# Will this change to a Trainium2 kernel pass its check?

The kernel runs 4 model parts in a row (lintf, samvit, mingru, tinystar) on the 8 cores of one Trainium2 chip. It is written with Tile and Bass and kept as a source tree under src/, which a build step joins into one file. The check builds it, runs it in the instruction-level simulator with the race detector on, and compares the outputs with a reference. The source before the change passes.

## The change

~~~diff
--- a/src/common/exchange.py
+++ b/src/common/exchange.py
@@ -5,7 +5,7 @@
 POOL = mybir.EngineType.Pool
 BUFFERS = {
     "state": ("lin_parts",),
-    "kv": ("sam_k", "sam_v"),
+    "window": ("sam_other",),
     "hidden_in": ("sam_hh",),
     "sums": ("sam_recv",),
     "normed": ("min_h",),
--- a/src/common/project.py
+++ b/src/common/project.py
@@ -1,11 +1,11 @@
 from src.common import mm, vectors
 from src.common.arena import bank
 from src.common.kit import P
-def project(k, s, b, w, x, kts, mts, n, bias, residual=None, ready=None, late=False):
-    out = bank(k, b, [P, mts, n])
-    mms = [vectors.bias_mm(k, out[:, m, :], bias, m, n) for m in range(mts)]
-    rest = [(out[:, m, :], *residual(m)) for m in range(mts)] if residual else []
-    product = list(mm.features(lambda m: out[:, m, :], w, x, range(kts), range(mts), ready))
+def project(k, s, b, w, x, kts, mts, n, bias, residual=None, ready=None, late=False, first=0):
+    out, ms = bank(k, b, [P, mts, n]), range(first, first + mts)
+    mms = [vectors.bias_mm(k, out[:, m - first, :], bias, m, n) for m in ms]
+    rest = [(out[:, m - first, :], *residual(m)) for m in ms] if residual else []
+    product = list(mm.features(lambda m: out[:, m - first, :], w, x, range(kts), ms, ready))
     return out, mm.chain(s.pe, mms + (product + rest if late else rest + product))
 def split_sum(k, s, tag, out, b, after):
     m = s.act.copy(k.t[f"{tag}_x2b"][:], out, after=after)
--- a/src/samvit/attention.py
+++ b/src/samvit/attention.py
@@ -9,7 +9,7 @@
     at = slice(PER * g, PER * g + PER)
     out = bank(k, plan.S[g], [P, PER, P])
     mms = [(out[:, i, :], k.t["sam_rev"][:], pb[:, PER * g + i]) for i in range(PER)]
-    mms += [(out[:, i, :], q[:, PER * g + i, :], keys[:, :, PER * g + i, :]) for i in range(PER)]
+    mms += [(out[:, i, :], q[:, PER * g + i, :], keys[:, PER * g + i, :]) for i in range(PER)]
     m = mm.chain(s.pe, mms)
     m = s.dve.tensor_reduce(mx[:, at], out, X, OP.max, negate=True, after=[m])
     for i in range(PER):
--- a/src/samvit/loads.py
+++ b/src/samvit/loads.py
@@ -1,6 +1,6 @@
 from src.common.stream import cols, rows
 def loads(ins):
-    for w in "kvq":
+    for w in "qkv":
         yield [("sam_w" + w, cols(ins["samvit_w_" + w]))]
     yield [("sam_wo", cols(ins["samvit_w_o"]))]
     for i in range(2):
--- a/src/samvit/plan.py
+++ b/src/samvit/plan.py
@@ -3,8 +3,7 @@
     ("const", "sam_rev", [P, P], BF),
     ("odd", "sam_pb", [P, 6, 2, 64], BF),
     ("odd", "sam_h", [P, 6, 64], BF),
-    ("recv", "sam_k", [P, 2, 6, 64], BF),
-    ("recv", "sam_v", [P, 768], BF),
+    ("recv", "sam_other", [P, 6, 64], BF),
     ("odd", "sam_q", [P, 6, P], BF),
     ("odd", "sam_mx", [P, 6], F32),
     ("odd", "sam_p", [P, 6, P], BF),
@@ -16,22 +15,25 @@
     ("odd", "sam_send", [P, 6, 64], BF, "sam_mix"),
     ("odd", "sam_x2", [P, 6, 64], F32),
     ("odd", "sam_a_c", [P, 4, 64], F32, "sam_x2"),
+    ("odd", "sam_all", [P, 6, P], BF, "sam_x2"),
     ("odd", "sam_x2b", [P, 6, 64], BF),
     ("odd", "sam_a_sq", [P, 4, 64], BF, "sam_x2b"),
     ("odd", "sam_sq", [P, 6, 64], BF),
+    ("odd", "sam_y", [P, 6, 64], BF),
+    ("odd", "sam_v", [P, 768], BF, "sam_sq"),
     ("odd", "sam_c", [P, 6, 64], F32),
     ("odd", "sam_a_t", [P, 6, 64], F32, "sam_c"),
     ("odd", "sam_own", [P, 6, 64], F32, "sam_c"),
+    ("odd", "sam_k", [P, 6, P], BF, "sam_c"),
     ("odd", "sam_rstd", [P, 64], F32),
     ("odd", "sam_a_rstd", [P, 64], F32, "sam_rstd"),
-    ("odd", "min_xt", [P, 4, 320], BF, "sam_x2"),
+    ("odd", "min_xt", [P, 4, 320], BF, "sam_p"),
     ("recv", "sam_hh", [P, 2, 6, 64], BF),
     ("recv", "sam_recv", [P, 6, 64], BF),
-    ("odd", "sam_y", [P, 6, 64], BF),
     ("odd", "sam_rows", [64, 768], BF, "sam_q"),
-    ("odd", "lin_rows0", [64, 512], BF, "sam_pt"),
+    ("odd", "lin_rows0", [64, 512], BF, "sam_rinv"),
 ]
-NORM_A, K, V, Q = (4, 5), 6, (7, 4), 5
+NORM_A, Q, K, V = (4, 5), 5, (6, 7), (4, 3)
 S, PT, DEN, MIX = (6, 7), (4, 5), 0, 1
 OUT, NORM_M = 2, (3, 0)
 MLP, ROWS = (4, 5, 6, 7, 1), 2
--- a/src/samvit/project_in.py
+++ b/src/samvit/project_in.py
@@ -5,21 +5,26 @@
 from src.samvit.config import EPS, FOLD, KT, N, SCALE, WIDTH
 def normed(k, s):
     y, h = k.t["lin_y1"], k.t["sam_h"]
-    norm.feature_norm(k, s, "sam_a", y[:], y[:], h, FOLD, WIDTH, EPS, "samvit_g_a", "samvit_b_a", plan.NORM_A, (None, None), idle=(3, 5, plan.K))
+    norm.feature_norm(k, s, "sam_a", y[:], y[:], h, FOLD, WIDTH, EPS, "samvit_g_a", "samvit_b_a", plan.NORM_A, (None, None), idle=(3, 5, plan.K[0]))
     s.holds(y, h, *(k.t["sam_a_" + n] for n in ("sq", "c", "t", "rstd")), k.t["ones"], k.t[EPS], k.t["cols_samvit"])
+def own_half(k, s):
+    s.pool.tensor_copy(k.t["sam_all"][:, :, 0:N], k.t["sam_h"][:])
+    s.holds(k.t["sam_h"], k.t["sam_all"])
 def keys_values(k, s):
-    h, k_all, v_all, wv = k.t["sam_h"], k.t["sam_k"], k.t["sam_v"], k.w["sam_wv"]
-    out, m = project.project(k, s, plan.K, mm.column_blocks([k.w["sam_wk"]], KT), lambda kt: h[:, kt, :], KT, KT, N, "samvit_b_k")
-    s.act.copy(k_all[:, 0], out, after=[m], last=[k.banks[plan.K]])
-    marks = []
+    h, keys, v, wv = k.t["sam_all"], k.t["sam_k"], k.t["sam_v"], k.w["sam_wv"]
+    ready = s.dve.tensor_copy(h[:, :, N:P], k.t["sam_other"][:])
+    for g in range(2):
+        at = slice(3 * g, 3 * g + 3)
+        w = mm.column_blocks([k.w["sam_wk"]], KT)
+        out, m = project.project(k, s, plan.K[g], w, lambda kt: h[:, kt, :], KT, 3, P, "samvit_b_k", ready=lambda kt: [ready], first=3 * g)
+        s.act.copy(keys[:, at, :], out, after=[m], last=[k.banks[plan.K[g]]])
     for g in range(2):
         b, at = plan.V[g], slice(g * 384, g * 384 + 384)
-        out = bank(k, b, [N, 384])
-        mms = [vectors.bias_row_mm(k, out[:, c * P : (c + 1) * P], "samvit_b_v", 3 * g + c, N) for c in range(3)]
+        out = bank(k, b, [P, 384])
+        mms = [vectors.bias_row_mm(k, out[:, c * P : (c + 1) * P], "samvit_b_v", 3 * g + c, P) for c in range(3)]
         m = mm.chain(s.pe, mms + [(out, h[:, kt, :], wv[:, kt, at]) for kt in range(KT)])
-        marks.append((s.dve.tensor_copy, s.act.copy)[g](v_all[0:N, at], out, after=[m]))
-    s.holds(h, k_all, v_all, k.t["ident"], k.t["vec_samvit"], k.slot_of["sam_wk"], k.slot_of["sam_wv"], *(k.banks[b] for b in plan.V))
-    return marks
+        (s.dve.tensor_copy, s.act.copy)[g](v[:, at], out, after=[m], last=[k.banks[b]])
+    s.holds(h, keys, v, k.t["sam_other"], k.t["ident"], k.t["vec_samvit"], k.slot_of["sam_wk"], k.slot_of["sam_wv"])
 def queries(k, s):
     h, q = k.t["sam_h"], k.t["sam_q"]
     out, m = project.project(k, s, plan.Q, mm.column_blocks([k.w["sam_wq"]], KT), lambda kt: h[:, kt, :], KT, KT, N, "samvit_b_q")
--- a/src/schedule.py
+++ b/src/schedule.py
@@ -87,17 +87,18 @@
 def samvit(k, take):
     with section(k, "sam_norm") as s:
         project_in.normed(k, s)
-    with section(k, "sam_kv") as s:
-        project_in.keys_values(k, s)
-    exchange.pair_swap(k, "kv", [(k.t["sam_k"][:, 1], k.t["sam_k"][:, 0]), (k.t["sam_v"][64:128, :], k.t["sam_v"][0:64, :])])
+    exchange.pair_swap(k, "window", [(k.t["sam_other"][:], k.t["sam_h"][:])])
     take(4)
     with section(k, "sam_q") as s:
+        project_in.own_half(k, s)
         project_in.queries(k, s)
         rows.to_rows(k, s, k.t["lin_y1"], k.t["lin_rows1"][:], lin_plan.REST[1]["rows"])
         s.holds(k.t["lin_rows1"], k.t["lin_y1"])
     outputs.send(k, "y0", 1)
     vectors.load(k, "tinystar", k.pool)
     first_half_mixed(k)
+    with section(k, "sam_kv") as s:
+        project_in.keys_values(k, s)
     with section(k, "sam_attention") as s:
         sam_second.attend(k, s, sam_attention.run(k, s))
     exchange.pair_swap(k, "hidden_in", [(k.t["sam_hh"][:, 1], k.t["sam_hh"][:, 0])])
~~~

## Review

The diff moves the pair exchange from keys and values to sam_h and adds, moves and aliases several tiles in src/samvit/plan.py. Which tiles, parents and pools stand in that plan before the change?

~~~text
$ cat -n src/samvit/plan.py | sed -n '1,60p'
1	from src.common.kit import BF, F32, P
2	TENSORS = [
3	    ("const", "sam_rev", [P, P], BF),
4	    ("odd", "sam_pb", [P, 6, 2, 64], BF),
5	    ("odd", "sam_h", [P, 6, 64], BF),
6	    ("recv", "sam_k", [P, 2, 6, 64], BF),
7	    ("recv", "sam_v", [P, 768], BF),
8	    ("odd", "sam_q", [P, 6, P], BF),
9	    ("odd", "sam_mx", [P, 6], F32),
10	    ("odd", "sam_p", [P, 6, P], BF),
11	    ("odd", "sam_pt", [P, 6, P], BF),
12	    ("odd", "sam_hid", [P, 12, P], BF, "sam_p"),
13	    ("odd", "sam_rinv", [P, 6, 64], F32),
14	    ("odd", "sam_t", [P, 6, 64], F32, "sam_rinv"),
15	    ("odd", "sam_mix", [P, 6, 64], BF),
16	    ("odd", "sam_send", [P, 6, 64], BF, "sam_mix"),
17	    ("odd", "sam_x2", [P, 6, 64], F32),
18	    ("odd", "sam_a_c", [P, 4, 64], F32, "sam_x2"),
19	    ("odd", "sam_x2b", [P, 6, 64], BF),
20	    ("odd", "sam_a_sq", [P, 4, 64], BF, "sam_x2b"),
21	    ("odd", "sam_sq", [P, 6, 64], BF),
22	    ("odd", "sam_c", [P, 6, 64], F32),
23	    ("odd", "sam_a_t", [P, 6, 64], F32, "sam_c"),
24	    ("odd", "sam_own", [P, 6, 64], F32, "sam_c"),
25	    ("odd", "sam_rstd", [P, 64], F32),
26	    ("odd", "sam_a_rstd", [P, 64], F32, "sam_rstd"),
27	    ("odd", "min_xt", [P, 4, 320], BF, "sam_x2"),
28	    ("recv", "sam_hh", [P, 2, 6, 64], BF),
29	    ("recv", "sam_recv", [P, 6, 64], BF),
30	    ("odd", "sam_y", [P, 6, 64], BF),
31	    ("odd", "sam_rows", [64, 768], BF, "sam_q"),
32	    ("odd", "lin_rows0", [64, 512], BF, "sam_pt"),
33	]
34	NORM_A, K, V, Q = (4, 5), 6, (7, 4), 5
35	S, PT, DEN, MIX = (6, 7), (4, 5), 0, 1
36	OUT, NORM_M = 2, (3, 0)
37	MLP, ROWS = (4, 5, 6, 7, 1), 2
~~~

The plan shows "odd" and "recv" tiles, some with a fifth field naming another tile; min_xt has 4 x 320 x 2 = 2560 bytes, more than the 1536 of sam_x2 or sam_p. How does src/common/exchange.py order the pair swap and its buffers?

~~~text
$ cat -n src/common/exchange.py | sed -n '1,80p'
1	from contextlib import contextmanager
2	from concourse import mybir
3	from concourse.replica_groups import get_hbm_peer
4	from src.common.plan import GROUPS
5	POOL = mybir.EngineType.Pool
6	BUFFERS = {
7	    "state": ("lin_parts",),
8	    "kv": ("sam_k", "sam_v"),
9	    "hidden_in": ("sam_hh",),
10	    "sums": ("sam_recv",),
11	    "normed": ("min_h",),
12	    "x": ("min_x",),
13	    "z": ("min_z",),
14	    "step": ("tin_hh",),
15	    "step_sums": ("tin_parts",),
16	    "y3": ("tin_rows",),
17	}
18	@contextmanager
19	def opened(k, gathers):
20	    outs = [k.t[n][:] for names in BUFFERS.values() for n in names] + [g[:, :] for g in gathers.values()]
21	    names = [*BUFFERS, *gathers]
22	    with k.tc.collective(replica_groups=GROUPS, sems=len(names), shared_outs=outs) as cc:
23	        k.cc, k.cc_sem = cc, dict(zip(names, cc.sems))
24	        yield
25	def all_gather(k, name, dst, src, pattern):
26	    inc = k.cc.remote_dma_broadcast_einops(dst, src, remote_sem=k.cc_sem[name], repeat=pattern)
27	    k.cc.wait_inc(k.cc_sem[name], inc, acquire=[dst])
28	def all_to_all(k, name, dst, src, pattern):
29	    inc = k.cc.remote_dma_broadcast_einops(dst, src, remote_sem=k.cc_sem[name], rearrange=pattern)
30	    k.cc.wait_inc(k.cc_sem[name], inc, acquire=[dst])
31	def pair_swap(k, name, moves):
32	    sem = k.cc_sem[name]
33	    for arm in k.tc.SwitchCoreId([POOL], n=128):
34	        to = get_hbm_peer(arm.pa)
35	        for dst, src in moves:
36	            k.cc.remote_dma(dst, src, remote_sem=sem, pid=to.peer_pid, routing_id=to.peer_routing_id, dma_engine_mask=to.peer_dma_mask)
37	    k.cc.wait_inc(sem, 16 * len(moves), acquire=[dst for dst, _ in moves])
~~~

pair_swap sends over the pool queue with one semaphore. The plan did not show how offsets are derived from the fifth field. Which order of sections and exchanges does src/schedule.py set up to the samvit stage?

~~~text
$ cat -n src/schedule.py | sed -n '1,80p'
1	from contextlib import ExitStack
2	from src import outputs, setup
3	from src.common import arena, consts, exchange, rows, tables, vectors
4	from src.common.kit import Kit
5	from src.common.ring import Ring
6	from src.common.section import section
7	from src.common.stream import Stream
8	from src.lintf import loads as lin_loads
9	from src.lintf import mix, norm_in, query, state
10	from src.lintf import plan as lin_plan
11	from src.lintf import second as lin_second
12	from src.mingru import gates, own, stats
13	from src.mingru import loads as min_loads
14	from src.mingru import plan as min_plan
15	from src.mingru import second as min_second
16	from src.samvit import attention as sam_attention
17	from src.samvit import bias as sam_bias
18	from src.samvit import loads as sam_loads
19	from src.samvit import plan as sam_plan
20	from src.samvit import project_in
21	from src.samvit import second as sam_second
22	from src.tinystar import attention as tin_attention
23	from src.tinystar import keys as tin_keys
24	from src.tinystar import loads as tin_loads
25	from src.tinystar import plan as tin_plan
26	from src.tinystar import queries
27	from src.tinystar import second as tin_second
28	SLOTS = 16
29	FLAT = "p a b -> p (a b)"
30	ORDER = [*range(16), 0, 6, 7, 8, 9, 10, 11, 12, 13, 1, 2]
31	PLANS = (consts.PLAN, vectors.PLAN, lin_plan.TENSORS, sam_plan.TENSORS, min_plan.TENSORS, tin_plan.TENSORS)
32	def run(tc, ins, outs):
33	    with ExitStack() as es:
34	        k = Kit(tc, ins, outs)
35	        es.enter_context(arena.placed(k, PLANS, SLOTS, min_plan.APART))
36	        k.gathers = outputs.gathers(k)
37	        es.enter_context(exchange.opened(k, k.gathers))
38	        es.enter_context(tc.manual_schedule())
39	        groups = [*lin_loads.loads(ins), *sam_loads.loads(ins), *min_loads.loads(ins), *tin_loads.loads(ins)]
40	        groups[16:16] = [tin_loads.past(ins, "k"), tin_loads.past(ins, "v")]
41	        take = Stream(k, groups, ORDER).take
42	        pid = setup.first(k, take)
43	        take(3)
44	        sam_bias.load(k, k.sp, pid)
45	        setup.zeros(k)
46	        lintf(k, take)
47	        samvit(k, take)
48	        mingru(k, take)
49	        tinystar(k, take)
50	def lintf(k, take):
51	    with section(k, "lin_in") as s:
52	        state.run(k, s, norm_in.run(k, s, norm_in.stats(k, s)))
53	    exchange.all_gather(k, "state", k.t["lin_parts"][:], k.t["lin_part"][:].rearrange(FLAT), "R p c -> S p R c")
54	    take(6, sent="lin_part")
55	    vectors.load(k, "samvit", k.pool)
56	    vectors.load(k, "mingru", k.pool)
57	    with section(k, "lin_q") as s:
58	        query.run(k, s)
59	    with section(k, "cols_lintf") as s:
60	        vectors.columns(k, s, "lintf", 2)
61	    with section(k, "lin_attend1") as s:
62	        x2 = lin_second.output(k, s, 1, mix.mixed(k, s, 1, mix.state(k, s)))
63	        ready = lin_second.normed(k, s, 1, *x2)
64	        tables.use(k, "gelu")
65	        ring = Ring(*lin_plan.REST[1]["ring"])
66	        lin_second.down(k, s, ring, 1, x2[0], lin_second.up(k, s, ring, ready))
67	    tables.use(k, "ln_exp")
68	    with section(k, "cols_samvit") as s:
69	        vectors.columns(k, s, "samvit", 3)
70	def first_half_mixed(k):
71	    with section(k, "lin_mixed0") as s:
72	        mix.mixed(k, s, 0)
73	def first_half_output(k):
74	    with section(k, "lin_output0") as s:
75	        lin_second.output(k, s, 0, None)
76	def first_half_norm(k):
77	    with section(k, "lin_norm0") as s:
78	        lin_second.normed(k, s, 0, None, None)
79	def first_half_mlp(k):
80	    with section(k, "lin_mlp0") as s:
~~~

Which sections follow the samvit norm in src/schedule.py, and where do take(4) and first_half_mixed stand?

~~~text
$ cat -n src/schedule.py | sed -n '81,160p'
81	        ring = Ring(*lin_plan.REST[0]["ring"])
82	        marks = lin_second.up(k, s, ring)
83	        tables.use(k, "ln_exp")
84	        m = lin_second.down(k, s, ring, 0, None, marks)
85	        rows.to_rows(k, s, k.t["lin_y0"], k.t["lin_rows0"][:], lin_plan.REST[0]["rows"], [m])
86	        s.holds(k.t["lin_rows0"])
87	def samvit(k, take):
88	    with section(k, "sam_norm") as s:
89	        project_in.normed(k, s)
90	    with section(k, "sam_kv") as s:
91	        project_in.keys_values(k, s)
92	    exchange.pair_swap(k, "kv", [(k.t["sam_k"][:, 1], k.t["sam_k"][:, 0]), (k.t["sam_v"][64:128, :], k.t["sam_v"][0:64, :])])
93	    take(4)
94	    with section(k, "sam_q") as s:
95	        project_in.queries(k, s)
96	        rows.to_rows(k, s, k.t["lin_y1"], k.t["lin_rows1"][:], lin_plan.REST[1]["rows"])
97	        s.holds(k.t["lin_rows1"], k.t["lin_y1"])
98	    outputs.send(k, "y0", 1)
99	    vectors.load(k, "tinystar", k.pool)
100	    first_half_mixed(k)
101	    with section(k, "sam_attention") as s:
102	        sam_second.attend(k, s, sam_attention.run(k, s))
103	    exchange.pair_swap(k, "hidden_in", [(k.t["sam_hh"][:, 1], k.t["sam_hh"][:, 0])])
104	    take(6)
105	    first_half_output(k)
106	    tables.use(k, "gelu")
107	    with section(k, "sam_mlp") as s:
108	        sam_second.mlp(k, s)
109	    exchange.pair_swap(k, "sums", [(k.t["sam_recv"][:], k.t["sam_send"][:])])
110	    with section(k, "tin_pair_keys") as s:
111	        tin_keys.pair_keys(k, s)
112	    tables.use(k, "ln_exp")
113	    with section(k, "min_cols") as s:
114	        vectors.columns(k, s, "mingru", 0)
115	    with section(k, "min_gain") as s:
116	        stats.fold_gain(k, s)
117	def mingru(k, take):
118	    with section(k, "sam_finish") as s:
119	        stats.normed(k, s, sam_second.finish(k, s, 4))
120	    exchange.all_gather(k, "normed", k.t["min_h"][:], k.t["min_sh"][:].rearrange(FLAT), "R p c -> S p R c")
121	    exchange.all_gather(k, "x", k.t["min_x"][:], k.t["sam_y"][:, 0:4, :].rearrange(FLAT), "R p c -> S p R c")
122	    take(1, arrived="min_h")
123	    first_half_norm(k)
124	    tables.use(k, "silu")
125	    with section(k, "sam_rows") as s:
126	        rows.to_rows(k, s, k.t["sam_y"], k.t["sam_rows"][:], sam_plan.ROWS)
127	        s.holds(k.t["sam_y"], k.t["sam_rows"], k.t["ident"])
128	    with section(k, "tin_cols") as s:
129	        vectors.columns(k, s, "tinystar", 1)
130	    with section(k, "tin_turn") as s:
131	        tin_keys.turn(k, s, range(6))
132	    with section(k, "min_gates") as s:
133	        gates.run(k, s)
134	    tables.use(k, "gelu")
135	    exchange.all_to_all(k, "z", k.t["min_z"][:], k.t["min_zs"][:].rearrange(FLAT), "R p (S c) -> S p R c")
136	    take(4, sent="min_zs")
137	    with section(k, "min_own") as s:
138	        own.run(k, s)
139	    first_half_mlp(k)
140	    outputs.send(k, "y1")
141	    outputs.send(k, "y0", 0)
142	    with section(k, "tin_pair_values") as s:
143	        tin_keys.pair_values(k, s)
144	    take(2)
145	    outputs.store(k, "y1")
146	    outputs.store(k, "y0")
147	    with section(k, "min_attend") as s:
148	        min_second.attend(k, s)
149	    with section(k, "min_mlp") as s:
150	        min_second.mlp(k, s)
151	    tables.use(k, "ln_exp")
152	def tinystar(k, take):
153	    with section(k, "tin_attention") as s:
154	        ready = queries.normed(k, s)
155	        q = queries.spread_heads(k, s, ready)
156	        mk, mv = queries.new_key_value(k, s)
157	        p = tin_attention.probabilities(k, s, tin_attention.maxima(k, s, q, mk))
158	        tin_second.attend(k, s, tin_attention.values(k, s, p, mv))
159	    tables.use(k, "gelu")
160	    exchange.all_gather(k, "step", k.t["tin_hh"][:], k.t["tin_hn"][:].rearrange(FLAT), "R p c -> S p R c")
~~~

The schedule puts take(4) after the pair swap. How does src/common/arena.py place aliased tiles and hand out banks?

~~~text
$ cat -n src/common/arena.py | sed -n '1,80p'
1	from contextlib import contextmanager
2	from src.common.kit import BF, F32, P
3	PRIVATE = ("const", "recv", "keys")
4	SHARED = ("even", "odd")
5	SLOT = 4608
6	def size_of(shape, dtype):
7	    n = 4 if dtype == F32 else 2
8	    for s in shape[1:]:
9	        n *= s
10	    return (n + 31) // 32 * 32
11	def layout(plans, slots):
12	    end = {r: 0 for r in PRIVATE + SHARED}
13	    spots = {}
14	    for plan in plans:
15	        at = {r: end[r] if r in PRIVATE else 0 for r in end}
16	        for region, name, shape, dtype, *over in plan:
17	            assert name not in spots, name
18	            if over:
19	                spots[name] = spots[over[0]]
20	                continue
21	            spots[name] = (region, at[region])
22	            at[region] += size_of(shape, dtype)
23	        for r in end:
24	            end[r] = max(end[r], at[r])
25	    base, total = {}, slots * SLOT * 2
26	    for r in PRIVATE + SHARED:
27	        base[r], total = total, total + end[r]
28	    return {name: base[region] + at for name, (region, at) in spots.items()}, total
29	def check_apart(plans, spots, apart):
30	    size = {name: size_of(shape, dtype) for plan in plans for _, name, shape, dtype, *_ in plan}
31	    for ones, others in apart:
32	        for a in ones:
33	            for b in others:
34	                assert spots[a] + size[a] <= spots[b] or spots[b] + size[b] <= spots[a], (a, b)
35	@contextmanager
36	def placed(k, plans, slots, apart=()):
37	    nc = k.nc
38	    spots, total = layout(plans, slots)
39	    check_apart(plans, spots, apart)
40	    with nc.sbuf_tensor("arena", [P, total // 2], BF) as arena:
41	        base = nc.lookup_mloc(arena).addr
42	        for plan in plans:
43	            for _, name, shape, dtype, *_ in plan:
44	                k.t[name] = nc.alloc_sbuf_tensor_at(name, list(shape), dtype, offset=base + spots[name])
45	        k.slots = [nc.alloc_sbuf_tensor_at(f"slot{i}", [P, SLOT], BF, offset=base + i * SLOT * 2) for i in range(slots)]
46	        k.banks = [nc.alloc_psum_tensor(f"bank{i}", [P, 512], F32) for i in range(8)]
47	        yield
48	def bank(k, i, shape, dtype=F32, base=0):
49	    n = 1
50	    for s in shape[1:]:
51	        n *= s
52	    ap = k.banks[i][:, :]
53	    if dtype == BF:
54	        ap = ap.bitcast(BF)
55	    ap = ap[base : base + shape[0], 0:n]
56	    if len(shape) == 3:
57	        ap = ap.rearrange("p (a b) -> p a b", a=shape[1])
58	    return ap
~~~

With arena.py offsets, sam_all takes odd bytes 9248 to 10784, sam_v 11552 to 13088, sam_k 13088 to 14624. The hazards are exchange order, banks and aliases. Memory hazards hang on how Tile learns of accesses under a manual schedule. What does a section in src/common/section.py hold and wait for?

~~~text
$ cat -n src/common/section.py | sed -n '1,80p'
1	from contextlib import contextmanager
2	NAMES = ("pe", "act", "dve", "pool")
3	class Lane:
4	    def __init__(self, name, engine, sem, done):
5	        self.engine, self.sem, self.done, self.n, self.passed = engine, sem, done, 0, {}
6	        self.serial = name == "pool"
7	    def wait(self, *marks):
8	        for lane, n in filter(None, marks):
9	            if self.passed.get(id(lane), 0) < n:
10	                self.engine.wait_ge(lane.sem, n)
11	                self.passed[id(lane)] = n
12	    def count(self, inst, last=()):
13	        inst.then_inc(self.sem, 1)
14	        self.n += 1
15	        if last:
16	            self.done.setdefault((self.sem, self.n), []).extend(t[:] for t in last)
17	        return self, self.n
18	    def __getattr__(self, name):
19	        call = getattr(self.engine, name)
20	        def counted(*args, after=(), last=(), **kw):
21	            self.wait(*after, (self, self.n) if self.serial else None)
22	            return self.count(call(*args, **kw), last)
23	        return counted
24	class Section:
25	    def __init__(self, k):
26	        self.done, self.held = {}, []
27	        self.lanes = [Lane(n, getattr(k, n), k.sems[n], self.done) for n in NAMES]
28	        self.pe, self.act, self.dve, self.pool = self.lanes
29	    def holds(self, *tensors):
30	        self.held += [t[:] for t in tensors]
31	    def close(self):
32	        for lane in self.lanes:
33	            if lane.n:
34	                self.done.setdefault((lane.sem, lane.n), []).extend(self.held)
35	@contextmanager
36	def section(k, name):
37	    s = Section(k)
38	    with k.tc.tile_critical(name=name, done=s.done):
39	        yield s
40	        s.close()
~~~

Attention consumes the keys, whose tile changes from [P, 2, 6, 64] to [P, 6, P], and the values, whose tile keeps its shape. How does src/samvit/attention.py index keys, values and the bias?

~~~text
$ cat -n src/samvit/attention.py | sed -n '1,60p'
1	from src.common import mm, softmax
2	from src.common.arena import bank
3	from src.common.kit import ACT, BF, OP, P, X
4	from src.samvit import plan
5	from src.samvit.config import KT, N
6	PER = 3
7	def scores(k, s, g):
8	    q, keys, pb, mx, p = (k.t["sam_" + n] for n in ("q", "k", "pb", "mx", "p"))
9	    at = slice(PER * g, PER * g + PER)
10	    out = bank(k, plan.S[g], [P, PER, P])
11	    mms = [(out[:, i, :], k.t["sam_rev"][:], pb[:, PER * g + i]) for i in range(PER)]
12	    mms += [(out[:, i, :], q[:, PER * g + i, :], keys[:, :, PER * g + i, :]) for i in range(PER)]
13	    m = mm.chain(s.pe, mms)
14	    m = s.dve.tensor_reduce(mx[:, at], out, X, OP.max, negate=True, after=[m])
15	    for i in range(PER):
16	        j = PER * g + i
17	        m = s.act.activation(p[:, j, :], out[:, i, :], ACT.Exp, bias=mx[:, j : j + 1], after=[m], last=[k.banks[plan.S[g]]] if i == PER - 1 else ())
18	    return m
19	def flipped(k, s, g, ready, copy):
20	    p, pt = k.t["sam_p"], k.t["sam_pt"]
21	    at = slice(PER * g, PER * g + PER)
22	    tp = bank(k, plan.PT[g], [P, PER, P], BF)
23	    m = mm.transposes(s.pe, ((tp[:, i, :], p[:, PER * g + i, :]) for i in range(PER)), k.t["ident"][:], after=[ready])
24	    return copy(pt[:, at, :], tp, after=[m], last=[k.banks[plan.PT[g]]])
25	def run(k, s):
26	    pt, v, rinv, mix = k.t["sam_pt"], k.t["sam_v"], k.t["sam_rinv"], k.t["sam_mix"]
27	    ready = [scores(k, s, g) for g in range(2)]
28	    flat = [flipped(k, s, 0, ready[0], s.dve.tensor_copy), flipped(k, s, 1, ready[1], s.act.copy)]
29	    out = bank(k, plan.MIX, [P, KT, N])
30	    sums = lambda out: [[(out[a : a + 64], k.t["ones"][:, a : a + 64], pt[:, :, a : a + 64])] for a in (0, 64)]
31	    md = softmax.inverse_sums(k, s, plan.DEN, [P, KT, N], sums, rinv[:], flat)
32	    for a in (0, 64):
33	        m = mm.chain(s.pe, ((out[a : a + 64, i, :], v[:, 128 * i + a : 128 * i + a + 64], pt[:, i, a : a + 64]) for i in range(KT)))
34	    m = s.dve.tensor_tensor(mix[:], out, rinv[:], OP.mult, after=[m, md], last=[k.banks[plan.MIX]])
35	    s.holds(*(k.t["sam_" + n] for n in ("q", "k", "v", "pb", "mx", "p", "pt", "rinv", "rev")), k.t["ident"], k.t["ones"])
36	    return m
~~~

Sections list finished tiles, inner order between the PE, DVE and ACT lanes comes here from explicit marks; sam_k lies over sam_c and sam_v over sam_sq and sam_y. New hazard: the sam_attention section may write sam_c and sam_sq while PE still reads keys or values. What does src/samvit/second.py write, after which marks?

~~~text
$ cat -n src/samvit/second.py | sed -n '1,80p'
1	from src.common import gelu, mm, norm, project
2	from src.common.kit import OP
3	from src.common.ring import Ring
4	from src.samvit import plan
5	from src.samvit.config import EPS, FOLD, HT, KT, N, WIDTH
6	def attend(k, s, mixed):
7	    y, mix, x2, x2b, hh = (k.t[n] for n in ("lin_y1", "sam_mix", "sam_x2", "sam_x2b", "sam_hh"))
8	    residual = lambda m: (k.t["ident"][:], y[:, FOLD[m], :])
9	    w = mm.column_blocks([k.w["sam_wo"]], KT)
10	    out, m = project.project(k, s, plan.OUT, w, lambda kt: mix[:, kt, :], KT, KT, N, "samvit_b_o", residual, ready=lambda kt: [mixed])
11	    xb, xf = project.split_sum(k, s, "sam", out, plan.OUT, [m])
12	    idle = (3, 4, plan.MLP[0])
13	    norm.feature_norm(k, s, "sam", x2[:], x2b[:], hh[:, 0], range(KT), WIDTH, EPS, "samvit_g_m", "samvit_b_m", plan.NORM_M, (xf, xb), idle)
14	    s.holds(y, mix, x2, x2b, hh, *(k.t["sam_" + n] for n in ("sq", "c", "t", "rstd")), k.slot_of["sam_wo"])
15	    s.holds(*(k.t[n] for n in ("ident", "ones", EPS, "vec_samvit", "cols_samvit")))
16	def mlp(k, s):
17	    hh, hid, x2, own, send = (k.t["sam_" + n] for n in ("hh", "hid", "x2", "own", "send"))
18	    up = mm.column_blocks([k.w["sam_up0"], k.w["sam_up1"]], 6)
19	    down = mm.row_blocks([k.w["sam_down0"], k.w["sam_down1"]], 6)
20	    ring = Ring(*plan.MLP)
21	    marks = gelu.up(k, s, ring, lambda kt: hh[:, :, kt, :], [None] * KT, up, KT, HT, 2 * N, "samvit_b_up", hid)
22	    for lo, b, out, m in gelu.down(k, s, ring, hid, marks, down, HT, KT, 2 * N, "samvit_b_down", bias_n=N, parts=2):
23	        at = slice(lo, lo + KT // 2)
24	        sent = s.act.copy(send[:, at, :], out[:, :, N : 2 * N], after=[m], last=[send])
25	        ring.free(b, s.dve.tensor_tensor(own[:, at, :], out[:, :, 0:N], x2[:, at, :], OP.add, after=[sent], last=[k.banks[b]]))
26	    s.holds(hh, hid, x2, own, k.t["ident"], k.t["vec_samvit"], *(k.slot_of[n] for n in ("sam_up0", "sam_up1", "sam_down0", "sam_down1")))
27	    return sent
28	def finish(k, s, first):
29	    y, own, recv = k.t["sam_y"], k.t["sam_own"], k.t["sam_recv"]
30	    marks = [s.dve.tensor_tensor(y[:, at, :], own[:, at, :], recv[:, at, :], OP.add) for at in (slice(0, first), slice(first, KT))]
31	    s.holds(y, own, recv)
32	    return marks[0]
~~~

The lines of src/samvit/second.py need the internal marks of the norm to be judged. Which engines write sq, c, t and rstd in src/common/norm.py, and after what?

~~~text
$ cat -n src/common/norm.py | sed -n '1,80p'
1	from src.common import mm, vectors
2	from src.common.arena import bank
3	from src.common.kit import ACT, OP, P
4	def spread(ap, n, m):
5	    return ap.unsqueeze(1).broadcast_to([P, n, m])
6	def inverse_root(k, s, out, var, scale, eps, after, last=()):
7	    m = s.act.activation(out, var, ACT.Ln, bias=k.t[eps][:], scale=scale, after=after, last=last)
8	    return s.act.activation(out, out, ACT.Exp, scale=-0.5, after=[m])
9	def reciprocal(k, s, out, in_, eps, after, last=()):
10	    m = s.act.activation(out, in_, ACT.Ln, bias=k.t[eps][:] if eps else 0.0, after=after, last=last)
11	    return s.act.activation(out, out, ACT.Exp, scale=-1.0, after=[m])
12	def affine(s, who, out, in_, g, b, after):
13	    if who == "act":
14	        return s.act.activation(out, in_, ACT.Identity, bias=b, scale=g, after=after)
15	    return s.dve.tensor_scalar(out, in_, g, b, OP.mult, OP.add, after=after)
16	def feature_norm(k, s, tag, x, xb, h, kts, width, eps, gain, shift, banks, after, idle=(0, 0, 0)):
17	    _, nd, n = x.shape
18	    nk = len(kts)
19	    sq, t, rstd = k.t[f"{tag}_sq"], k.t[f"{tag}_t"], k.t[f"{tag}_rstd"]
20	    src, m = x, after[0]
21	    if shift is not None:
22	        tot = bank(k, banks[0], [P, n])
23	        m = mm.chain(s.pe, ((tot, k.t["ones"][:], xb[:, kt, :]) for kt in kts), after=[after[1]])
24	        src = k.t[f"{tag}_c"][:]
25	        m = s.dve.scalar_tensor_tensor(src, spread(tot, nd, n), -1.0 / width, x, OP.mult, OP.add, after=[m, after[0]], last=[k.banks[banks[0]]])
26	        mm.idle(k, s, idle[0], banks[1])
27	    centred = m
28	    m = s.act.activation(sq[:], src, ACT.Square, after=[m])
29	    var = bank(k, banks[1], [P, n])
30	    m = mm.chain(s.pe, ((var, k.t["ones"][:], sq[:, kt, :]) for kt in kts), after=[m], last=[sq])
31	    mm.idle(k, s, idle[1], idle[2])
32	    for lo, hi in ((0, nd), (nd, nk)):
33	        if hi > lo:
34	            g = s.dve.tensor_tensor(t[:, lo:hi, :], src[:, kts[lo] : kts[lo] + hi - lo, :], vectors.spread(k, gain, lo, hi, n), OP.mult, after=[centred])
35	    m = inverse_root(k, s, rstd[:], var, 1.0 / width, eps, [m], last=[k.banks[banks[1]]])
36	    out = h if shift is None else t
37	    m = s.dve.tensor_tensor(out[:, 0:nk, :], t[:, 0:nk, :], spread(rstd[:], nk, n), OP.mult, after=[m, g])
38	    if shift is not None:
39	        m = s.dve.tensor_tensor(h[:, 0:nk, :], t[:, 0:nk, :], vectors.spread(k, shift, 0, nk, n), OP.add, after=[m])
40	    return [m] * nk
~~~

Inner order in second.py and norm.py goes through the mixed mark before sq and c are written. project gains a first offset, and the key projection now passes ready. What do features, column_blocks and chain in src/common/mm.py do with kt, m and ready?

~~~text
$ cat -n src/common/mm.py | sed -n '1,80p'
1	def chain(pe, mms, after=(), last=()):
2	    mms = list(mms)
3	    pe.wait(*after)
4	    for i, (out, lhsT, rhs, *marks) in enumerate(mms):
5	        if marks:
6	            pe.wait(*marks[0])
7	        inst = pe.engine.matmul(out, lhsT, rhs, start=i == 0, stop=i == len(mms) - 1)
8	    return pe.count(inst, last)
9	def idle(k, s, n, b, after=()):
10	    s.pe.wait(*after)
11	    ones, out = k.t["ones"], k.banks[b]
12	    for i in range(n):
13	        inst = s.pe.engine.matmul(out[:, :], ones[:], ones[:, 0:1].broadcast_to([128, 512]), start=True, stop=True)
14	    if n:
15	        s.pe.count(inst, [out])
16	        s.holds(ones)
17	def transposes(pe, pairs, ident, after=(), last=()):
18	    pe.wait(*after)
19	    for out, in_ in pairs:
20	        inst = pe.engine.transpose(out, in_, ident)
21	    return pe.count(inst, last)
22	def features(out, w, x, kts, mts, ready=None):
23	    for kt in kts:
24	        for i, m in enumerate(mts):
25	            yield (out(m), w(kt, m), x(kt), ready(kt)) if ready and i == 0 else (out(m), w(kt, m), x(kt))
26	def column_blocks(w, per):
27	    return lambda kt, m: w[m // per][:, kt, m % per * 128 : (m % per + 1) * 128]
28	def row_blocks(w, per):
29	    return lambda kt, m: w[kt // per][:, kt % per, m * 128 : (m + 1) * 128]
~~~

Project indexing with first agrees with mm.py. The release of held tiles and the entry waits of a section rest on the library. Where do docs/ describe remote_dma, critical sections and their waits?

~~~text
$ grep -rnE 'remote_dma|tile_critical|critical section|boundary' docs
(library or docs, not printed)
~~~

The grep in docs/ pointed to programming-models/02-tile.md lines 118 to 140 and 86. What does a section with done wait for at entry?

~~~text
$ cat -n docs/trainium-docs/programming-models/02-tile.md | sed -n '114,176p'
(library or docs, not printed)
~~~

With done=, Tile makes a body instruction wait for work from before the section on the tensors it accesses; tensors placed by alloc_sbuf_tensor_at count as aliases if they share bytes and were given distinct names, and Tile orders accesses to them like overlapping accesses to one tensor, in code around the sections and where a section begins or ends. The order inside the body is left to the kernel. By default the sends of tc.collective share four completion semaphores.

## Verdict

1. The pair now swaps sam_h into sam_other; both cores compute keys and values for 128 positions, after the swap.
2. Arrival: sam_other is a private recv tile in shared_outs, and wait_inc expects 16 for one move and acquires it. Tile then orders the DVE read.
3. sam_all: Pool writes columns 0:64 in sam_q, where it is held; DVE writes the rest in sam_kv. Tile makes PE wait for Pool, and ready makes it wait for DVE.
4. Overlaps: sam_k 13088-14624 shares sam_c; sam_v 11552-13088 covers sam_sq and sam_y; sam_all shares sam_x2. Inside sam_attention, x2, c and sq follow the mixed mark and PE's value matmuls. finish writes sam_y at 12320-13088, clear of sam_own. min_xt 3872-6432, sam_rows 2304-3840 and lin_rows0 6944-7968 stay apart.
5. Banks 6, 7, 4, 3 are released by their copies; 384 F32 columns fit 512. The first offset indexes weights correctly.
6. Positions stay own then other in keys, values and bias.
7. The largest risk is overlap inside one section; the marks close it. Likely result: passes.

Forecast: passes.

## The check

~~~text
tile_stack_lintf_samvit_mingru_tinystar.py: 50 modules, 1488 lines
Relative error of output 0 in the simulator: 2.576e-03
Relative error of output 1 in the simulator: 3.557e-03
Relative error of output 2 in the simulator: 4.698e-03
Relative error of output 3 in the simulator: 5.223e-03
1 passed
~~~

## What the pass rests on

The check passed, and the forecast agreed with it. The wait most worth testing is ready in keys_values of src/samvit/project_in.py, the line that holds PE for the DVE copy of sam_other. What does the check report once that argument is removed?

In sam_kv, DVE copies sam_other into columns 64 to 127 of sam_all, and ready makes PE wait for that copy before the first key matmul that reads sam_all. Tile orders PE behind Pool's copy in the earlier section, but adds no wait between instructions of one body. Without the argument, PE can read the columns while they still hold bytes that DVE wrote through sam_a_c, which shares the start of sam_x2 with sam_all. The kernel should fail with a read of another tensor's bytes, or with the race detector's report if DVE happens to be earlier.

~~~diff
--- a/src/samvit/project_in.py
+++ b/src/samvit/project_in.py
@@ -16,7 +16,7 @@
     for g in range(2):
         at = slice(3 * g, 3 * g + 3)
         w = mm.column_blocks([k.w["sam_wk"]], KT)
-        out, m = project.project(k, s, plan.K[g], w, lambda kt: h[:, kt, :], KT, 3, P, "samvit_b_k", ready=lambda kt: [ready], first=3 * g)
+        out, m = project.project(k, s, plan.K[g], w, lambda kt: h[:, kt, :], KT, 3, P, "samvit_b_k", first=3 * g)
         s.act.copy(keys[:, at, :], out, after=[m], last=[k.banks[plan.K[g]]])
     for g in range(2):
         b, at = plan.V[g], slice(g * 384, g * 384 + 384)
~~~

A bad read: the simulator likely stops at a PE matmul in sam_kv that reads sam_all, with bytes potentially conflicting with sam_a_c, before the DVE copy; a RaceCondition between these two is the less likely outcome.

~~~text
tile_stack_lintf_samvit_mingru_tinystar.py: 50 modules, 1488 lines
E   concourse.bass_interp.WorkerFailure: Worker process crashed during simulation: 1 (exit code 1), 2 (exit code 1), 3 (exit code 1), 4 (exit code 1), 5 (exit code 1), 6 (exit code 1), 7 (exit code 1), 8 (exit code 1)
E   Worker 1 raised RuntimeError: Attempt to read data for sbuf tensor timed_kernel/sam_all_153 (id: 66) accessed memory that's potentially conflicting with
E     - timed_kernel/sam_a_c_152 (debug: Some(OpDebugInfo(OpDebugInfoData { op_name: None, tensorizer_id: None, filename: Some("tile_stack_lintf_samvit_mingru_tinystar.py"), lineno: Some(114), bass_funcname: Some("common_arena__placed"), kernel_name: Some("test_tile_stack_lintf_samvit_mingru_tinystar:timed_kernel"), 
E    [len(self.mem_ids) = 157]
E   caused by RuntimeError: in instruction I-1277: OpDebugInfo(OpDebugInfoData { op_name: None, tensorizer_id: None, filename: Some("tile_stack_lintf_samvit_mingru_tinystar.py"), lineno: Some(304), bass_funcname: Some("common_mm__chain"), kernel_name: Some("test_tile_stack_lintf_samvit_mingru_tinystar:timed_kernel"), 
E   (The other workers' errors are in this exception's `raised`, and on stderr.)
1 failed
~~~

## Why

In keys_values of src/samvit/project_in.py, DVE copies sam_other into columns 64 to 127 of sam_all, and ready makes PE wait for that copy before its first key matmul that reads sam_all. By programming-models/02-tile.md, Tile adds no waits between the instructions of a tile_critical body. The changed kernel passed with ready. Without it, the run stopped in a matmul issued by chain of src/common/mm.py: worker 1 read sam_all on bytes potentially conflicting with sam_a_c; src/samvit/plan.py places both at sam_x2. The runs do not isolate the arrival of sam_other, Pool's copy or the overlaps of sam_k and sam_v. In these runs, PE's matmuls on a tile that DVE partly filled in the same section held with a mark between copy and matmul, and failed without it.

Read before the verdict: src/samvit/plan.py:1-60, src/common/exchange.py:1-80, src/schedule.py:1-80, src/schedule.py:81-160, src/common/arena.py:1-80, src/common/section.py:1-80, src/samvit/attention.py:1-60, src/samvit/second.py:1-80, src/common/norm.py:1-80, src/common/mm.py:1-80, docs/trainium-docs/programming-models/02-tile.md:114-176.
